# Will this change to a Trainium2 kernel pass its check?

The kernel runs 3 model parts in a row (pythia410, gru, glmedge) on the 8 cores of one Trainium2 chip. It is written with Tile and Bass and kept as a source tree under src/, which a build step joins into one file. The check builds it, runs it in the instruction-level simulator with the race detector on, and compares the outputs with a reference. The source before the change passes.

## The change

~~~diff
--- a/src/common/weave.py
+++ b/src/common/weave.py
@@ -2,7 +2,8 @@
     for s in stages:
         for _ in s:
             pass
-def play(chains, order):
-    for letter in order.replace(" ", ""):
-        next(chains[letter], None)
+def play(chains, *lines):
+    for letter in "".join(lines).replace(" ", ""):
+        if next(chains[letter], None) is None:
+            raise ValueError(f"no piece of {letter} is left")
 
--- a/src/gru/config.py
+++ b/src/gru/config.py
@@ -1,6 +1,7 @@
 from src.common.names import ALL
 STEPS, B, KT = 8, 64, 8
-GROUPS = ((0, 1), (1, 3), (3, 5), (5, 6), (6, 8))
+GROUPS = ((0, 1), (1, 3), (3, 5), (5, 8))
+MOST = 192
 EPS = 1e-5
 N = "gru_"
 def spec():
--- a/src/gru/loads.py
+++ b/src/gru/loads.py
@@ -1,6 +1,6 @@
 from src.common.names import P, bass
 def vectors(v, stream, i, pid):
-    for name in ("g_m", "b_m", "b_mup", "b_o", "b_mdown"):
+    for name in ("g_m", "b_m", "b_mup", "b_o"):
         v.load(stream, "g_" + name, i[name][:])
     for g in range(3):
         v.load(stream, f"g_b_in{g}", i["b_in"][bass.ds(pid * P + g * 1024, P)])
@@ -11,6 +11,7 @@
         src = i[k].rearrange("(k p) c -> p k c", p=P)
         setattr(m, w + "_in", [stream.load(getattr(m, w)[:, :, g, :], src[:, :, bass.ds(pid * P + g * 1024, P)]) for g in range(3)])
 def mlp(m, stream, i):
+    m.brow_in = stream.load(m.brow[:], i["b_mdown"].rearrange("(o p) -> o p", o=1))
     m.wo_in, m.wup_in, m.wdn_in = (stream.pieces(w[:], i[k].rearrange("(k p) c -> p k c", p=P), 1, n)
                                    for w, k, n in ((m.wo, "w_o", 1), (m.wup, "w_mup", 2), (m.wdn, "w_mdown", 2)))
 
--- a/src/gru/mlp.py
+++ b/src/gru/mlp.py
@@ -1,80 +1,89 @@
 from src.common.names import ACT, ALU, P
 from src.common.norms import rsqrt
-from src.common.pe import chain
+from src.common.pe import chain, turn
 from src.gru.config import B, EPS, KT
 def project(L, m, v, ring, X, odd, s0, s1):
-    pe, dve, n = L.pe, L.dve, (s1 - s0) * B
+    pe, dve, n, cols = L.pe, L.dve, (s1 - s0) * B, slice(s0 * B, s1 * B)
     bank = ring.take(pe)
     pe.wait(m.h_in[s1], *m.wo_in)
-    out = bank.f32(s1 - s0, B)
-    done = pe.mark(chain(pe, out, [(m.wo[:, i, :], m.hT[:, s0 + 1:s1 + 1, i, :]) for i in range(KT)]))
-    dve.wait(done, v.ready, m.x1b_sent)
-    x, x1 = odd.rearrange("p c t -> p (c t)")[:, s0 * B:s1 * B], m.x1[:, s0 * B:s1 * B]
-    a = dve.mark(dve.eng.scalar_tensor_tensor(m.x1b[:, 0:n], bank.f32(n), v.f32("g_b_o"), x, op0=ALU.add, op1=ALU.add))
+    done = pe.mark(chain(pe, bank.f32(s1 - s0, B), [(m.wo[:, i, :], m.hT[:, s0 + 1:s1 + 1, i, :]) for i in range(KT)]))
+    x, x1 = odd.rearrange("p c t -> p (c t)")[:, cols], m.rs[:, 0, 0:n]
+    dve.wait(done, v.ready)
+    a = dve.mark(dve.eng.scalar_tensor_tensor(m.x1h[:, cols], bank.f32(n), v.f32("g_b_o"), x, op0=ALU.add, op1=ALU.add))
     b = dve.mark(dve.eng.scalar_tensor_tensor(x1, bank.f32(n), v.f32("g_b_o"), x, op0=ALU.add, op1=ALU.add))
     bank.free = (b,)
-    m.turn += 1
-    m.xa_in, m.x1b_sent = X.x1.gather(m.xa[:, m.turn % 2, :, 0:n], m.x1b[:, 0:n], "R p t -> S p R t", a)
+    dve.wait(b)
+    m.x1_in[s0] = dve.mark(dve.eng.tensor_tensor(m.x1l[:, cols], x1, m.x1h[:, cols], op=ALU.subtract))
+    m.xa_in, _ = X.x1.gather(m.xa[:, :, 0:n], m.x1h[:, cols], "R p t -> S p R t", a)
     yield 8 * (0.004 + n * 0.00047)
-def norm(L, m, k, ring, s0, s1):
+def center(L, m, k, ring, s0, s1):
     pe, act, dve, n = L.pe, L.act, L.dve, (s1 - s0) * B
     bank = ring.take(pe)
     pe.wait(m.xa_in, k.ready)
-    xa = m.xa[:, m.turn % 2, :, 0:n]
-    a = pe.mark(chain(pe, bank.f32(n), [(k.avg[:], xa[:, i, :]) for i in range(KT)]))
-    c, sq = m.cc[:, :, 0:n], m.sq[:, :, 0:n]
+    a = pe.mark(chain(pe, bank.f32(n), [(k.avg[:], m.xa[:, i, 0:n]) for i in range(KT)]))
     dve.wait(a)
-    a = dve.mark(dve.eng.tensor_tensor(c, xa, bank.f32(n).unsqueeze(1).to_broadcast([P, KT, n]), op=ALU.subtract))
-    bank.free = (a,)
-    act.wait(a)
-    b = act.mark(act.eng.square(sq, c))
+    m.c_in = []
+    for half in (slice(0, KT // 2), slice(KT // 2, KT)):
+        c = m.cc[:, half, 0:n]
+        m.c_in.append(dve.mark(dve.eng.tensor_tensor(c, m.xa[:, half, 0:n], bank.f32(n).unsqueeze(1).to_broadcast([P, KT // 2, n]), op=ALU.subtract)))
+        act.wait(m.c_in[-1])
+        m.sq_in = act.mark(act.eng.square(m.sq[:, half, 0:n], c))
+    bank.free = (m.c_in[-1],)
     yield 8 * (0.004 + n * 0.00047)
+def widen(L, m, k, ring, X, s0, s1):
+    pe, act, dve, n = L.pe, L.act, L.dve, (s1 - s0) * B
     bank = ring.take(pe)
-    pe.wait(b)
-    b = pe.mark(chain(pe, bank.f32(n), [(k.avg[:], m.sq[:, i, 0:n]) for i in range(KT)]))
-    dve.wait(b)
-    read, r = rsqrt(dve, dve, m.rs[:, 2, 0:n], bank.f32(n), EPS, [m.rs[:, i, 0:n] for i in range(3)])
-    bank.free = (read,)
-    dve.wait(r)
-    m.norm_in = dve.mark(dve.eng.tensor_tensor(sq, c, m.rs[:, 2, 0:n].unsqueeze(1).to_broadcast([P, KT, n]), op=ALU.mult))
-    yield 8 * (0.004 + n * 0.00047)
-def widen(L, m, ring, X, s0, s1):
-    pe, act, n = L.pe, L.act, (s1 - s0) * B
-    bank = ring.take(pe)
-    pe.wait(m.norm_in, m.wup_ready)
+    pe.wait(*m.c_in, m.wup_ready)
     out = bank.f32(2, n)
     for u in range(2):
-        ins = chain(pe, out[:, u, :], [(m.wup[:, i, u * P:(u + 1) * P], m.sq[:, i, 0:n]) for i in range(KT)])
-    a = pe.mark(ins)
+        ins = chain(pe, out[:, u, :], [(m.wup[:, i, u * P:(u + 1) * P], m.cc[:, i, 0:n]) for i in range(KT)])
+    done = pe.mark(ins)
+    yield 16 * (0.004 + n * 0.00047)
+    other = ring.take(pe)
+    pe.wait(m.sq_in)
+    a = pe.mark(chain(pe, other.f32(n), [(k.avg[:], m.sq[:, i, 0:n]) for i in range(KT)]))
+    dve.wait(a)
+    read, r = rsqrt(dve, dve, m.rs[:, 2, 0:n], other.f32(n), EPS, [m.rs[:, i, 0:n] for i in range(3)])
+    other.free = (read,)
+    dve.wait(r, done)
+    a = dve.mark(dve.eng.tensor_tensor(out, out, m.rs[:, 2, 0:n].unsqueeze(1).to_broadcast([P, 2, n]), op=ALU.mult))
     act.wait(a, m.hid_sent)
     for u in range(2):
-        ins = act.eng.activation(m.hid[:, u, 0:n], out[:, u, :], ACT.Relu, bias=m.bup[:, u:u + 1])
+        ins = act.eng.activation(m.hid[:, u * n:u * n + n], out[:, u, :], ACT.Relu, bias=m.bup[:, u:u + 1])
     a = act.mark(ins)
     bank.free = (a,)
-    m.hg_turn = 1 - m.hg_turn
-    m.hg_in, m.hid_sent = X.hid.gather(m.hg[:, m.hg_turn, :, :, 0:n], m.hid[:, :, 0:n], "R p u t -> S p R u t", a)
-    yield 16 * (0.004 + n * 0.00047)
-def narrow(L, m, v, k, ring, X, Q, y1d, yg, s0, s1):
-    pe, act, dve, n = L.pe, L.act, L.dve, (s1 - s0) * B
+    m.hg_in, m.hid_sent = X.hid.gather(m.hg[:, :, 0:2 * n], m.hid[:, 0:2 * n], "R p x -> S p R x", a)
+    yield 8 * (0.004 + n * 0.00047)
+def narrow(L, m, k, ring, X, Q, y1d, s0, s1):
+    pe, act, n = L.pe, L.act, (s1 - s0) * B
+    blocks = [(at, min(P, n - at)) for at in range(0, n, P)]
     bank = ring.take(pe)
-    pe.wait(m.hg_in, *m.wdn_in)
-    hg = m.hg[:, m.hg_turn]
-    a = pe.mark(chain(pe, bank.f32(n), [(m.wdn[:, i, :], hg[:, i // 2, i % 2, 0:n]) for i in range(2 * KT)]))
-    dve.wait(a, m.yg_sent, *m.y1b_read)
-    y = dve.mark(dve.eng.scalar_tensor_tensor(m.y1b[:, 0:n], bank.f32(n), v.f32("g_b_mdown"), m.x1[:, s0 * B:s1 * B], op0=ALU.add, op1=ALU.add))
-    bank.free = (y,)
-    if s0 == 0:
-        m.yg_in, m.yg_sent = X.yg.gather(yg, m.y1b[:, 0:48], "R p t -> S p R t", y)
-    yield 16 * (0.004 + n * 0.00047)
+    out = [bank.f32(2, P)[0:rows, j, :] for j, (_, rows) in enumerate(blocks)]
+    pe.wait(m.x1_in[s0], m.brow_in, k.ready, *m.wdn_in)
+    for j, (at, rows) in enumerate(blocks):
+        t = slice(s0 * B + at, s0 * B + at + rows)
+        chain(pe, out[j], [(k.ones[0:1, 0:rows], m.brow[:]), (m.x1h[:, t], k.ident[:]), (m.x1l[:, t], k.ident[:])], first=(j == 0), last=False)
+    pe.wait(m.hg_in)
+    for j, (at, rows) in reversed(list(enumerate(blocks))):
+        a = pe.mark(chain(pe, out[j], [(m.hg[:, i // 2, i % 2 * n + at:i % 2 * n + at + rows], m.wdn[:, i, :]) for i in range(2 * KT)], first=False, last=(j == 0)))
+    act.wait(a, *m.rows_sent)
+    for j, (_, rows) in enumerate(blocks):
+        m.y1_in = act.mark(act.eng.copy(m.rows[0:rows, j, :], out[j]))
+    bank.free = (m.y1_in,)
+    m.rows_sent = []
+    for j, (at, rows) in enumerate(blocks):
+        dst, src = y1d[at:at + rows, :].rearrange("p (r c) -> p r c", c=P), m.rows[0:rows, j, :]
+        m.rows_sent += [Q.store(dst[:, 0, :], src, m.y1_in), X.first.send(("y1", "y1b")[j], lambda rank, dst=dst: dst[:, rank, :], src, m.y1_in)]
+    yield len(blocks) * 16 * 0.066
+def first(L, m, k, ring, X, yg):
+    pe, dve = L.pe, L.dve
     bank = ring.take(pe)
-    pe.wait(y)
-    out = bank.t[:, :].bitcast(m.y1b.dtype)[0:n, 0:P]
-    b = pe.mark(pe.eng.transpose(out, m.y1b[:, 0:n], k.ident[:]))
-    m.y1b_read = (b,)
-    act.wait(b, *m.rows_sent)
-    r = act.mark(act.eng.copy(m.rows[0:n, :], out))
-    bank.free = (r,)
-    dst = y1d.rearrange("p (r c) -> p r c", c=P)
-    m.rows_sent = Q.store(dst[:, 0, :], m.rows[0:n, :], r), X.first.send("y1", lambda rank: dst[:, rank, :], m.rows[0:n, :], r)
+    pe.wait(m.y1_in)
+    a = pe.mark(turn(pe, bank.bf16(m.rows.dtype, B), m.rows[0:B, 0, :], k.ident))
+    dve.wait(a)
+    a = dve.mark(dve.eng.tensor_copy(m.yT[:], bank.bf16(m.rows.dtype, 48)))
+    bank.free = (a,)
+    m.yg_in, _ = X.yg.gather(yg, m.yT[:], "R p t -> S p R t", a)
+    m.rows_sent.append(a)
     yield 0.07
 
--- a/src/gru/plan.py
+++ b/src/gru/plan.py
@@ -1,19 +1,18 @@
 from types import SimpleNamespace
 from src.common.names import BF16, CORES, F32, P
-from src.gru.config import B, KT, STEPS
+from src.gru.config import B, KT, MOST, STEPS
 def table():
     gates = [(k, (P, B), F32) for k in ("rb", "nt", "z", "u", "v", "w", "state")]
     return [("win", (P, KT, 3, P), BF16), ("wbk", (P, KT, 3, P), BF16), ("wo", (P, KT, P), BF16), ("wup", (P, KT, 2 * P), BF16),
             ("wdn", (P, 2 * KT, P), BF16), ("bcol", (P, 3, B), BF16), ("h0", (B, 9, P), BF16), ("hT", (P, STEPS + 1, KT, B), BF16),
             ("th", (P, 2 * B), F32), ("mine", (P, 2, B), BF16), *gates, ("bup", (P, 2), F32),
-            ("x1", (P, STEPS * B), F32), ("x1b", (P, P), BF16), ("xa", (P, 2, KT, P), BF16), ("cc", (P, KT, P), BF16),
-            ("sq", (P, KT, P), BF16), ("rs", (P, 3, P), F32), ("hid", (P, 2, P), BF16), ("hg", (P, 2, CORES, 2, P), BF16),
-            ("y1b", (P, P), BF16), ("rows", (P, P), BF16)]
+            ("x1h", (P, STEPS * B), BF16), ("x1l", (P, STEPS * B), BF16), ("xa", (P, KT, MOST), BF16), ("cc", (P, KT, MOST), BF16),
+            ("sq", (P, KT, MOST), BF16), ("rs", (P, 3, MOST), F32), ("hid", (P, 2 * MOST), BF16), ("hg", (P, CORES, 2 * MOST), BF16),
+            ("brow", (1, P), BF16), ("yT", (P, 48), BF16), ("rows", (P, 2, P), BF16)]
 def place(arena, at):
     t, end = arena.table("g", table(), at)
     m = SimpleNamespace(**t)
     m.bank_free, m.sent, m.state_in, m.th_free, m.h_in = [None] * 2, [None] * 2, None, None, {}
-    m.x1b_sent = m.hid_sent = m.yg_sent = None
-    m.rows_sent, m.y1b_read, m.turn, m.hg_turn = (), (), 0, 0
+    m.hid_sent, m.rows_sent, m.x1_in = None, (), {}
     return m, end
 
--- a/src/main.py
+++ b/src/main.py
@@ -49,7 +49,7 @@
 def start(tc, w):
     w.L = L = Lanes(tc)
     w.S, w.Q = Stream(tc, L.sp, "w", 16), Stream(tc, L.act, "v", 12)
-    w.X = SimpleNamespace(**{n: Channel(tc, L, n, d) for n, d in CHANNELS.items()}, first=ToFirst(tc, L, "first", 2, ("y0", "y1", "y2")))
+    w.X = SimpleNamespace(**{n: Channel(tc, L, n, d) for n, d in CHANNELS.items()}, first=ToFirst(tc, L, "first", len(schedule.ORDER), ("y0", "y1", "y1b", "y2")))
     w.v = Vectors(w.k)
     w.hello = hello(tc, L)
     w.k.ready = consts.make(L, w.k)
@@ -76,6 +76,7 @@
             done[fin, 5] = touched(tc.nc, before, tensors)
             done[rows_in, 2] = touched(tc.nc, before, (*w.y0d, *w.y1d, w.y2d))
         with tc.If(w.pid == 0):
-            for d in rows:
-                tc.nc.sync.dma_start(out=w.rows_of[d.name], in_=d[:, :], max_dma_last_dim=512 if more else 4096)
+            for n, d in enumerate(rows):
+                queue = tc.nc.sync if more or n % 2 == 0 else tc.nc.scalar
+                queue.dma_start(out=w.rows_of[d.name], in_=d[:, :], max_dma_last_dim=512 if more else 4096)
 
--- a/src/pythia410/attend.py
+++ b/src/pythia410/attend.py
@@ -44,7 +44,7 @@
             jn = min(4, t + 1 - j0)
             bank = ring.take(pe)
             s = bank.f32(jn, P)
-            pe.wait(m.nm_in[t], m.ones_in)
+            pe.wait(m.nm_in[t], m.pick_in)
             for j in range(j0, j0 + jn):
                 ins = pe.eng.matmul(s[:, j - j0, :], m.qk[0:66, 2 + h, j * P:(j + 1) * P], m.qk[0:66, h, ts], start=True, stop=(j != t))
                 if j == t:
--- a/src/pythia410/ln.py
+++ b/src/pythia410/ln.py
@@ -30,7 +30,9 @@
         m.xs_in[c] = act.mark(act.eng.copy(m.xs[:, c], tx[:, :, 32 * i:32 * i + 32]))
     bank.free = (m.xs_in[c],)
     yield 0.3
-def warm(L, k, ring):
+def warm(L, m, k, ring):
+    L.act.wait(k.ready)
+    L.act.eng.sqrt(m.mx[:, 0, 0, 0:1], k.ones[:, 0:1])
     bank = ring.take(L.pe)
     L.pe.wait(k.ready)
     for _ in range(12):
--- a/src/pythia410/loads.py
+++ b/src/pythia410/loads.py
@@ -1,10 +1,11 @@
 from src.common.names import P, bass
 from src.pythia410.config import CH
-def vectors(m, stream, i):
-    cols = (("g_a", 0, 8), ("b_a", 8, 8), ("g_m", 16, 8), ("b_m", 24, 8), ("b_up", 32, 4), ("b_o", 36, 1), ("b_down", 37, 1))
-    m.vec_in = [stream.load(m.vecb[:, at:at + n], i[name].rearrange("(p k) -> p k", p=P)) for name, at, n in cols]
-def small(m, stream, i):
+def vectors(m, stream, i, part):
+    cols = ((("g_a", 0, 8), ("b_a", 8, 8)), (("g_m", 16, 8), ("b_m", 24, 8), ("b_up", 32, 4), ("b_o", 36, 1), ("b_down", 37, 1)))[part]
+    m.vec_in[part] = [stream.load(m.vecb[:, at:at + n], i[name].rearrange("(p k) -> p k", p=P)) for name, at, n in cols]
+def biases(m, stream, i):
     m.brow_in = [stream.load(m.brow[:, a, :], i[k].rearrange("(o p) -> o p", o=1)) for a, k in enumerate(("b_q", "b_k", "b_v"))]
+def angles(m, stream, i):
     m.csr_in = [stream.load(m.csr[:, a, :], i[k].rearrange("(t p) n -> t (p n)", p=P)) for a, k in enumerate(("cos", "sin"))]
 def tokens(m, streams, i, pid, j):
     x = i["x"].rearrange("(c q) d -> c q d", q=CH)
--- a/src/pythia410/plan.py
+++ b/src/pythia410/plan.py
@@ -21,7 +21,7 @@
         b[name] = arena.place("p_" + name, (P, 2, D), BF16, at=arena.at("p_pT") + 4096 * n, life=(0, 0))
     m = SimpleNamespace(**f, **b)
     m.xT = [m.xT0, m.xT1]
-    m.xh_done, m.x_in, m.xs_in, m.land_in, m.xT_in, m.xT_done = {}, {}, {}, {}, {}, {}
+    m.xh_done, m.x_in, m.xs_in, m.land_in, m.xT_in, m.xT_done, m.vec_in = {}, {}, {}, {}, {}, {}, {}
     m.qb_free, m.qk_in, m.v_in, m.nm_in, m.nm_free, m.pT_in, m.pT_free = [None] * 2, {}, {}, {}, [None] * 2, {}, [None] * 4
     m.mix_free, m.mixT_in, m.mixT_free, m.xb_free, m.hid_in, m.hid_free = [None] * 2, {}, [None] * 2, [None] * 2, {}, [None] * 2
     m.part_in, m.part_sent, m.mix_in, m.recv_in, m.y_read, m.rows_sent, m.xg_in = {}, None, {}, {}, None, (), {}
--- a/src/pythia410/prepare.py
+++ b/src/pythia410/prepare.py
@@ -3,13 +3,11 @@
 from src.common.pe import chain, turn
 from src.pythia410.config import KT, NT, T
 def constants(L, m, k):
-    g = L.pool.eng
-    a = L.pool.mark(g.memset(m.va[:, :, :, 64:65], 1.0))
-    L.pool.wait(k.ready, a)
-    L.pool.wait(L.pool.mark(g.memset(m.qk[64:66, 2:4, :], 1.0)))
-    m.ones_in = L.pool.mark(g.affine_select(m.qk[64:66, 2:4, :], m.qk[64:66, 2:4, :], pattern=[[-1, 2], [0, T]],
-                                            compare_op=ALU.is_equal, fill=0.0, base=0, channel_multiplier=1))
-    L.pool.wait(m.ones_in)
+    m.ones_in = L.pool.mark(L.pool.eng.memset(m.va[:, :, :, 64:65], 1.0))
+    L.act.wait(k.ready)
+    for h in range(2):
+        ins = L.act.eng.copy(m.qk[64:66, 2 + h, :], k.ident[64:66, 64 + h:65 + h].to_broadcast([2, T]))
+    m.pick_in = L.act.mark(ins)
 def angles(L, m, k, ring):
     pe, dve = L.pe, L.dve
     bank = ring.take(pe)
@@ -24,29 +22,31 @@
     bank.free = (m.cs_in,)
 def qkv(L, m, k, ring):
     pe, dve = L.pe, L.dve
-    dve.wait(*m.vec_in)
-    m.vec_ready = dve.mark(dve.eng.tensor_copy(m.vec[:], m.vecb[:]))
+    dve.wait(*m.vec_in[0])
+    ready = dve.mark(dve.eng.tensor_copy(m.vec[:, 0:16], m.vecb[:, 0:16]))
     bank = ring.take(pe)
-    pe.wait(k.ready, *m.vec_in, *m.wqkv_in, *m.brow_in)
+    pe.wait(k.ready, *m.vec_in[0], *m.wqkv_in, *m.brow_in)
     out = bank.f32(3, P)
     chain(pe, out, [(m.vecb[:, 8 + j:9 + j].to_broadcast([P, P]), m.wqkv[:, :, j, :]) for j in range(KT)], last=False)
     a = pe.mark(chain(pe, out, [(k.ones[0:1, :], m.brow[:])], first=False))
-    m.wqkv_ready = fold(dve, [m.wqkv[:, :, j, :] for j in range(KT)], m.vec[:, 0:KT], a, m.vec_ready)
+    m.wqkv_ready = fold(dve, [m.wqkv[:, :, j, :] for j in range(KT)], m.vec[:, 0:KT], a, ready)
     m.bqkv_in = dve.mark(dve.eng.tensor_copy(m.bqkv[:].rearrange("p a e -> p (a e)"), bank.f32(384)))
     bank.free = (m.bqkv_in,)
 def up(L, m, ring):
     pe, dve = L.pe, L.dve
+    dve.wait(*m.vec_in[1])
+    ready = dve.mark(dve.eng.tensor_copy(m.vec[:, 16:38], m.vecb[:, 16:38]))
     bank = ring.take(pe)
-    pe.wait(*m.wup_in)
+    pe.wait(*m.vec_in[1], *m.wup_in)
     out = bank.f32(4)
     for h in range(4):
         ins = chain(pe, out[:, h:h + 1], [(m.wup[:, j, h:512:4], m.vecb[:, 24 + j:25 + j]) for j in range(KT)])
     a = pe.mark(ins)
-    dve.wait(a, m.vec_ready)
+    dve.wait(a, ready)
     b = dve.mark(dve.eng.tensor_tensor(m.bup[:], out, m.vec[:, 32:36], op=ALU.add))
     dve.eng.tensor_tensor(m.bout[:], m.vec[:, 36:37], m.vec[:, 37:38], op=ALU.add)
     bank.free = (b,)
     dve.wait(b)
     dve.eng.tensor_scalar(m.bup[:], m.bup[:], 0.5, None, op0=ALU.mult)
-    m.wup_ready = fold(dve, [m.wup[:, j, :] for j in range(KT)], m.vec[:, 16:16 + KT], a, m.vec_ready)
+    m.wup_ready = fold(dve, [m.wup[:, j, :] for j in range(KT)], m.vec[:, 16:16 + KT], a, ready)
 
--- a/src/schedule.py
+++ b/src/schedule.py
@@ -19,11 +19,13 @@
     L, S, Q, k, p, ring = w.L, w.S, w.Q, w.k, w.p, w.ring
     loads.tokens(p, (S, Q), w.pi, w.pid, 0)
     loads.tokens(p, (S,), w.pi, w.pid, 1)
-    loads.qkv_weights(p, S, w.pi)
+    loads.vectors(p, S, w.pi, 0)
+    loads.biases(p, S, w.pi)
+    loads.qkv_weights(p, Q, w.pi)
     loads.up_weights(p, S, w.pi)
-    loads.vectors(p, Q, w.pi)
-    loads.small(p, Q, w.pi)
-    warm(L, k, ring)
+    loads.vectors(p, S, w.pi, 1)
+    loads.angles(p, S, w.pi)
+    warm(L, p, k, ring)
     run(norm(L, p, k, ring, w.X, 0))
     send(p, w.X, 0)
 def prepares(w):
@@ -38,9 +40,10 @@
     yield 0.0
 def others(w):
     L, k, v, g, e = w.L, w.k, w.v, w.g, w.e
-    e_prepare.tables(L, e)
     g_loads.vectors(v, w.S, w.gi, w.pid)
     e_loads.vectors(v, w.S, w.ei)
+    yield 0.0
+    e_prepare.tables(L, e)
     e_loads.angles(e, w.S, w.ei)
     yield 0.0
     v.turn(L, w.ring.take(L.pe), k.ident, k.ready)
@@ -51,9 +54,9 @@
     yield from spread(L, p, 0)
     for c in range(5):
         yield from qkv(L, p, k, ring, c)
+        yield from up(L, p, ring, c)
         if c < 4:
             yield from spread(L, p, c + 1)
-        yield from up(L, p, ring, c)
         for t in (2 * c, 2 * c + 1):
             yield from attend.peaks(L, p, k, ring, t)
 def backs(w):
@@ -77,15 +80,14 @@
         for s in (2 * c, 2 * c + 1):
             yield from steps.step(w.L, w.g, w.X, s)
 def gru_rows(w):
-    L, g, ring = w.L, w.g, w.ring
+    L, g, k, ring = w.L, w.g, w.k, w.ring
     for n, (s0, s1) in enumerate(GROUPS):
-        if n != 3:
-            yield from g_mlp.project(L, g, w.v, ring, w.X, w.p.odd, s0, s1)
-        yield from g_mlp.norm(L, g, w.k, ring, s0, s1)
-        yield from g_mlp.widen(L, g, ring, w.X, s0, s1)
-        if n == 2:
-            yield from g_mlp.project(L, g, w.v, ring, w.X, w.p.odd, *GROUPS[3])
-        yield from g_mlp.narrow(L, g, w.v, w.k, ring, w.X, w.Q, w.y1d[n], w.e.yg[:], s0, s1)
+        yield from g_mlp.project(L, g, w.v, ring, w.X, w.p.odd, s0, s1)
+        yield from g_mlp.center(L, g, k, ring, s0, s1)
+        yield from g_mlp.widen(L, g, k, ring, w.X, s0, s1)
+        yield from g_mlp.narrow(L, g, k, ring, w.X, w.Q, w.y1d[n], s0, s1)
+        if n == 0:
+            yield from g_mlp.first(L, g, k, ring, w.X, w.e.yg[:])
 def glm_keys(w):
     for q in range(6):
         yield from e_prepare.keys(w.L, w.e, w.k, w.ring, q)
@@ -107,38 +109,34 @@
     g_loads.recurrent(g, S, w.gi, w.pid)
     yield 0.0
     loads.columns(p, S, w.pi, w.pid)
-    for q in range(2):
-        e_loads.keys(e, S, w.ei, q)
-    yield 0.0
     g_loads.mlp(g, S, w.gi)
     yield 0.0
-    for q in range(2, 4):
-        e_loads.keys(e, S, w.ei, q)
-        yield 0.0
-    S.lane.wait(p.xg_in[1])
     e_loads.kv_weights(e, S, w.ei)
-    yield 0.0
     e_loads.values(e, S, w.ei)
     yield 0.0
-    for q in range(4, 6):
+    for q in range(6):
         e_loads.keys(e, S, w.ei, q)
-        yield 0.0
+        if q:
+            yield 0.0
     e_loads.q_weights(e, S, w.ei, p.xT_in[4], p.xT_done[3])
     yield 0.0
     e_loads.out_weights(e, S, w.ei, p.xT_done[4])
     yield 0.0
 ORDER = (
-    "PNPPFPFFLT TNLFFFFFFF OLFFFFFFB BBBBBBBFBB OBLFFFOFFB FFFBBBBBBB BBFFFBBBFB KBBBTBLFBF CBFFFBBBFB BBBBMFGFBG "
-    "KGGGCTFFFF FCFFFKBGBR BGFBBBFBGG LBBBBBGRBB GBFRFFBBFB BRBFGBBLBF FBKRLCGFFR RFCFFFBFGF BBRFGBGBLB RBBGBFFBBG "
-    "BFBBLGRBLF FFBBBBBRFB RBFBRBEGGR FECECFREFF EEFFERFFGE RFBGGFGGBC BRBRRBKBRB BBKGBREEGB E",
-    "RBRRBBEBBE BBBBRBBLBR BBBBEBEREC EECRR",
+    ("PNPPOFPTTFFLNLFF FFFF F FFFF",
+     "FLO BB F BBBB FF BBBB FFBFF F BBBBBBBBB",
+     "FFFF O F BB F L BBBB FF CT BBBB L FFBCFF BBBBBBBBB",
+     "GGGGG F FFFFFFFF FC BB FT GGR KL M BBBBBBBB FF KL BBBB R O FFBCRFFR GGGGG BBBBBBBBB R",
+     "F FFFFFFFF R GGR BB C BBBB KL BBBB KL BBBB GGGR GG BCR BBBBBBBBB R L"),
+    ("FF GG C FF C FFRRFFL GGGGG FFFFFF R FFFFFF R BB EKR GG EEK BBBBBB EEEEE BBBBBB R",),
+    ("R BBBB E B EE BBBB R E BBBBB R E R EE C EEE C R",),
 )
 def parts(w):
     chains = dict(P=prepares(w), N=norm(w.L, w.p, w.k, w.ring, w.X, 1), F=fronts(w), B=backs(w), C=close(w), T=late_sends(w), O=others(w), G=gru_steps(w), R=gru_rows(w),
                   M=g_prepare.mlp(w.L, w.g, w.v, w.ring), K=glm_keys(w), E=glm(w), L=later_loads(w))
+    rows = [*w.y0d[0:3], w.y1d[0]], [w.y0d[3], *w.y1d[1:3]], [w.y0d[4], w.y1d[3], w.y2d]
     begin(w)
-    play(chains, ORDER[0])
-    yield *w.y0d[0:4], *w.y1d[0:2]
-    play(chains, ORDER[1])
-    yield w.y0d[4], *w.y1d[2:5], w.y2d
+    for lines, done in zip(ORDER, rows, strict=True):
+        play(chains, *lines)
+        yield done
 
~~~

## Review

The change touches the gru, pythia410 and schedule files plus main.py and src/common/weave.py. src/main.py: how are the arena, the channels, the first-worker channel and the output rows set up, and in what order?

~~~text
$ cat -n src/main.py | sed -n '1,80p'
1	from contextlib import ExitStack
2	from types import SimpleNamespace
3	from src import schedule
4	from src.common import consts
5	from src.common.arena import SIZE, Arena
6	from src.common.banks import Ring, all_banks
7	from src.common.exchange import Channel, hello
8	from src.common.lanes import Lanes
9	from src.common.names import BF16, P
10	from src.common.point import ToFirst
11	from src.common.sections import close, lengths, touched
12	from src.common.stream import Stream
13	from src.common.vectors import Vectors
14	from src.common.vectors import table as vector_table
15	from src.glmedge import config as e_config
16	from src.glmedge import plan as e_plan
17	from src.gru import config as g_config
18	from src.gru import plan as g_plan
19	from src.pythia410 import config as p_config
20	from src.pythia410 import plan as p_plan
21	CHANNELS = dict(xhat=5, part=2, odd=4, state=2, x1=2, hid=2, yg=1, mix=1)
22	def input_shard_spec():
23	    return p_config.spec() | g_config.spec() | e_config.spec()
24	def tile_stack_pythia410_gru_glmedge_kernel(tc, ins, outs):
25	    nc = tc.nc
26	    w = SimpleNamespace(pid=nc.partition_id(), L=None)
27	    w.pi, w.gi, w.ei = ({n.removeprefix(c): a for n, a in ins.items() if n.startswith(c)} for c in (p_config.N, g_config.N, e_config.N))
28	    w.rows_of = {}
29	    w.y0d = [block(nc, w, 0, outs[0][256 * c:256 * c + 256, :]) for c in range(5)]
30	    w.y1d = [block(nc, w, 1, outs[1][64 * a:64 * b, :]) for a, b in g_config.GROUPS]
31	    w.y2d = block(nc, w, 2, outs[2][:, :])
32	    base = -(-nc.sbuf_base // 32) * 32
33	    with nc.sbuf_tensor("arena", [P, SIZE // 2], BF16), ExitStack() as stack:
34	        A = Arena(nc, base)
35	        fixed, at = A.table("k", consts.table() + vector_table(), 0)
36	        w.k = SimpleNamespace(**fixed)
37	        w.p, _, at = p_plan.place(A, at)
38	        w.g, at = g_plan.place(A, at)
39	        w.e, at = e_plan.place(A, at)
40	        print("arena end", at, "of", SIZE)
41	        banks = all_banks(nc, stack)
42	        w.ring, w.g.banks = Ring(banks[0:6]), banks[6:8]
43	        tensors = [r.t for r in banks] + [t for m in (w.k, w.p, w.g, w.e) for t in vars(m).values() if hasattr(t, "manual_sbuf_range")]
44	        store(tc, w, schedule.parts(w), tensors)
45	def block(nc, w, n, dst):
46	    d = nc.dram_tensor(f"rows_{len(w.rows_of)}_of_{n}", list(dst.shape), BF16)
47	    w.rows_of[d.name] = dst
48	    return d
49	def start(tc, w):
50	    w.L = L = Lanes(tc)
51	    w.S, w.Q = Stream(tc, L.sp, "w", 16), Stream(tc, L.act, "v", 12)
52	    w.X = SimpleNamespace(**{n: Channel(tc, L, n, d) for n, d in CHANNELS.items()}, first=ToFirst(tc, L, "first", 2, ("y0", "y1", "y2")))
53	    w.v = Vectors(w.k)
54	    w.hello = hello(tc, L)
55	    w.k.ready = consts.make(L, w.k)
56	def store(tc, w, parts, tensors):
57	    fin, rows_in, more = tc.alloc_semaphore("fin"), tc.alloc_semaphore("rows_in"), True
58	    while more:
59	        done, before = {}, lengths(tc.nc)
60	        with tc.tile_critical(done=done):
61	            if w.L is None:
62	                start(tc, w)
63	            rows = next(parts)
64	            more = not any(d is w.y2d for d in rows)
65	            close(w.L, fin)
66	            if not more:
67	                for n in CHANNELS:
68	                    getattr(w.X, n).settle(w.L.pool)
69	                w.L.pool.wait(*w.hello)
70	            w.L.sp.wait(*w.p.rows_sent, *w.g.rows_sent, *w.e.y2_sent)
71	            w.S.settle(w.L.sp)
72	            w.Q.settle(w.L.sp)
73	            w.L.sp.eng.nop().then_inc(rows_in, 1)
74	            w.X.first.settle()
75	            w.L.pool.eng.nop().then_inc(rows_in, 1)
76	            done[fin, 5] = touched(tc.nc, before, tensors)
77	            done[rows_in, 2] = touched(tc.nc, before, (*w.y0d, *w.y1d, w.y2d))
78	        with tc.If(w.pid == 0):
79	            for d in rows:
80	                tc.nc.sync.dma_start(out=w.rows_of[d.name], in_=d[:, :], max_dma_last_dim=512 if more else 4096)
~~~

main.py places the tables of k, p, g and e in order in one arena, and its lines 60-77 join sections through the semaphores fin and rows_in. src/common/exchange.py: how many sends of a channel may be outstanding?

~~~text
$ cat -n src/common/exchange.py | sed -n '1,24p'
1	class Channel:
2	    def __init__(self, tc, lanes, name, depth=2):
3	        self.pool, self.depth, self.k = lanes.pool, depth, 0
4	        self.arrive = [tc.alloc_semaphore(f"{name}_arrive{i}") for i in range(depth)]
5	        self.sent = [tc.alloc_semaphore(f"{name}_sent{i}") for i in range(depth)]
6	    def gather(self, dst, src, pattern, *after):
7	        return self._send(dst, src, dict(repeat=pattern), after)
8	    def swap(self, dst, src, pattern, *after):
9	        return self._send(dst, src, dict(rearrange=pattern), after)
10	    def _send(self, dst, src, how, after):
11	        g, (turn, i) = self.pool.eng, divmod(self.k, self.depth)
12	        self.k += 1
13	        self.pool.wait(*after)
14	        ins = g.remote_dma_broadcast_einops(dst, src, remote_sem=self.arrive[i], local_sem=self.sent[i], **how)
15	        return (self.arrive[i], 16 * (turn + 1)), (self.sent[i], g.remote_dma_broadcast_local_sem_inc * (turn + 1))
16	    def settle(self, lane):
17	        inc = self.pool.eng.remote_dma_broadcast_local_sem_inc
18	        for i in range(min(self.k, self.depth)):
19	            turns = (self.k - i - 1) // self.depth + 1
20	            lane.wait((self.sent[i], inc * turns), (self.arrive[i], 16 * turns))
21	def hello(tc, lanes):
22	    heard, told = tc.alloc_semaphore("hello"), tc.alloc_semaphore("hello_told")
23	    ins = lanes.pool.eng.remote_sem_update_broadcast(heard, told)
24	    return (heard, ins.ins.remote_sem_inc()), (told, ins.ins.local_sem_inc())
~~~

Channel gives each slot an arrival count of 16 per turn and returns the sent mark, while the new code drops the x1 and yg sent marks. The hazards are the va ones and the single-buffered xa and hg. How does src/schedule.py cut its chains into pieces, so that the letters of the new ORDER can be counted?

~~~text
$ cat -n src/schedule.py | sed -n '1,80p'
1	from src.common.weave import play, run
2	from src.glmedge import attend as e_attend
3	from src.glmedge import loads as e_loads
4	from src.glmedge import prepare as e_prepare
5	from src.glmedge import project as e_project
6	from src.glmedge.output import output
7	from src.gru import loads as g_loads
8	from src.gru import mlp as g_mlp
9	from src.gru import prepare as g_prepare
10	from src.gru import steps
11	from src.gru.config import GROUPS
12	from src.pythia410 import attend, loads, prepare
13	from src.pythia410.down import down
14	from src.pythia410.ln import norm, send, spread, warm
15	from src.pythia410.qkv import qkv
16	from src.pythia410.total import total
17	from src.pythia410.up import up
18	def begin(w):
19	    L, S, Q, k, p, ring = w.L, w.S, w.Q, w.k, w.p, w.ring
20	    loads.tokens(p, (S, Q), w.pi, w.pid, 0)
21	    loads.tokens(p, (S,), w.pi, w.pid, 1)
22	    loads.qkv_weights(p, S, w.pi)
23	    loads.up_weights(p, S, w.pi)
24	    loads.vectors(p, Q, w.pi)
25	    loads.small(p, Q, w.pi)
26	    warm(L, k, ring)
27	    run(norm(L, p, k, ring, w.X, 0))
28	    send(p, w.X, 0)
29	def prepares(w):
30	    L, k, p, ring = w.L, w.k, w.p, w.ring
31	    prepare.constants(L, p, k)
32	    yield 0.0
33	    prepare.qkv(L, p, k, ring)
34	    yield 0.0
35	    prepare.angles(L, p, k, ring)
36	    yield 0.0
37	    prepare.up(L, p, ring)
38	    yield 0.0
39	def others(w):
40	    L, k, v, g, e = w.L, w.k, w.v, w.g, w.e
41	    e_prepare.tables(L, e)
42	    g_loads.vectors(v, w.S, w.gi, w.pid)
43	    e_loads.vectors(v, w.S, w.ei)
44	    e_loads.angles(e, w.S, w.ei)
45	    yield 0.0
46	    v.turn(L, w.ring.take(L.pe), k.ident, k.ready)
47	    yield from g_prepare.state(L, g, v, k, w.ring)
48	    yield from e_prepare.rotation(L, e, k)
49	def fronts(w):
50	    L, p, k, ring = w.L, w.p, w.k, w.ring
51	    yield from spread(L, p, 0)
52	    for c in range(5):
53	        yield from qkv(L, p, k, ring, c)
54	        if c < 4:
55	            yield from spread(L, p, c + 1)
56	        yield from up(L, p, ring, c)
57	        for t in (2 * c, 2 * c + 1):
58	            yield from attend.peaks(L, p, k, ring, t)
59	def backs(w):
60	    L, p, k, ring = w.L, w.p, w.k, w.ring
61	    for c in range(5):
62	        for f in (attend.shift, attend.weights, attend.mix):
63	            for t in (2 * c, 2 * c + 1):
64	                yield from f(L, p, k, ring, t)
65	        yield from attend.turn_mix(L, p, k, ring, c)
66	        yield from down(L, p, ring, w.X, c)
67	def late_sends(w):
68	    for c in range(1, 5):
69	        send(w.p, w.X, c, w.p.recv_in[c - 3] if c > 2 else w.p.land_in[0])
70	        yield 0.0
71	def close(w):
72	    for c in range(5):
73	        yield from total(w.L, w.p, w.k, w.ring, w.X, w.Q, c, w.y0d)
74	def gru_steps(w):
75	    for c in range(4):
76	        yield from steps.drive(w.L, w.g, w.k, w.p.xg, w.p.xg_in, c)
77	        for s in (2 * c, 2 * c + 1):
78	            yield from steps.step(w.L, w.g, w.X, s)
79	def gru_rows(w):
80	    L, g, ring = w.L, w.g, w.ring
~~~

The new ORDER gives F 81, B 116, G 28, R 21, L 11, E 18, C 10, and nine B letters stand between the two widen pieces of group 1, where the new code holds a bank over a yield. banks.py: does Ring.take notice a bank still held?

~~~text
$ cat -n src/common/banks.py | sed -n '1,32p'
1	from src.common.names import F32, P
2	class Bank:
3	    def __init__(self, tensor):
4	        self.t, self.free = tensor, ()
5	    def f32(self, *shape):
6	        return self._view(self.t[:, :], shape)
7	    def bf16(self, dtype, *shape):
8	        return self._view(self.t[:, :].bitcast(dtype), shape)
9	    @staticmethod
10	    def _view(ap, shape):
11	        n = 1
12	        for k in shape:
13	            n *= k
14	        ap = ap[:, 0:n]
15	        if len(shape) == 1:
16	            return ap
17	        names = " ".join(f"d{i}" for i in range(len(shape)))
18	        return ap.rearrange(f"p ({names}) -> p {names}", **{f"d{i}": k for i, k in enumerate(shape)})
19	class Ring:
20	    def __init__(self, banks):
21	        self.banks, self.k = banks, 0
22	    def take(self, pe):
23	        for _ in self.banks:
24	            bank = self.banks[self.k % len(self.banks)]
25	            self.k += 1
26	            if bank.free is not None:
27	                pe.wait(*bank.free)
28	                bank.free = None
29	                return bank
30	        raise RuntimeError("every bank is held")
31	def all_banks(nc, stack):
32	    return [Bank(stack.enter_context(nc.psum_tensor(f"bank{k}", [P, 512], F32))) for k in range(8)]
~~~

Ring.take skips held banks and raises only if all six are held, so a bank kept over a yield is not overwritten. pe.py: how does chain set start and stop, and which part of ident does turn use?

~~~text
$ grep -rnE . src/common/pe.py
1:def chain(pe, out, pairs, first=True, last=True):
2:    for i, (w, x) in enumerate(pairs):
3:        ins = pe.eng.matmul(out, w, x, start=(first and i == 0), stop=(last and i == len(pairs) - 1))
4:    return ins
5:def turn(pe, out, in_, ident):
6:    n = in_.shape[0]
7:    return pe.eng.transpose(out, in_, ident[0:n, 0:n])
~~~

Chain sets start on its first matmul when first is true and stop on its last when last is true; the new narrow gives block j=1 no start of its own, a hazard of accumulating on stale PSUM. Do the docs say what region a start flag of one matmul resets?

~~~text
$ grep -rnE 'start=|start flag|zero region|pending.?zero|start_tensor|accumulation (group|flag)|`start`' docs
(library or docs, not printed)
~~~

The grep pointed to docs/trainium-docs/memories/02-psum.md lines 124 to 173: a start clears the write bits of the whole bank on the quadrants written, so the opening matmul of block 0 also covers block 1. Do lines 154 to 173 of that page accept the interleaved blocks?

~~~text
$ cat -n docs/trainium-docs/memories/02-psum.md | sed -n '154,173p'
(library or docs, not printed)
~~~

The pythia410 norm file, lines 1 to 46: how many pieces do norm and spread yield?

~~~text
$ cat -n src/pythia410/ln.py | sed -n '1,46p'
1	from src.common.names import ALU, BF16, P
2	from src.common.pe import turn
3	from src.pythia410.config import EPS, KT, D
4	def norm(L, m, k, ring, X, j):
5	    pe, act, dve = L.pe, L.act, L.dve
6	    e, n = dve.eng, (P, 32)[j]
7	    x = m.xin[0:n, j, :]
8	    dve.wait(*m.x_in[j])
9	    e.bn_stats(m.st[0:n, j, 0, :], x[:, 0:512])
10	    a = dve.mark(e.bn_stats(m.st[0:n, j, 1, :], x[:, 512:1024]))
11	    dve.wait(a)
12	    a = dve.mark(e.bn_aggr(m.mv[0:n, j, :], m.st[0:n, j].rearrange("p a s -> p (a s)")))
13	    dve.wait(a)
14	    a = dve.mark(e.tensor_scalar(m.rs[0:n, j:j + 1], m.mv[0:n, j, 1:2], EPS, None, op0=ALU.add))
15	    dve.wait(a)
16	    a = dve.mark(e.reciprocal(m.rs[0:n, j:j + 1], m.rs[0:n, j:j + 1]))
17	    act.wait(a)
18	    a = act.mark(act.eng.sqrt(m.rs[0:n, j:j + 1], m.rs[0:n, j:j + 1]))
19	    dve.wait(a)
20	    a = dve.mark(e.tensor_scalar(m.xh[0:n, j, :], x, m.mv[0:n, j, 0:1], m.rs[0:n, j:j + 1], op0=ALU.subtract, op1=ALU.mult))
21	    yield 0.0
22	    bank = ring.take(pe)
23	    pe.wait(a, k.ready)
24	    tx = bank.bf16(BF16, KT, n)
25	    for i in range(KT):
26	        ins = turn(pe, tx[:, i, :], m.xh[0:n, j, i:D:KT], k.ident)
27	    m.xh_done[j] = b = pe.mark(ins)
28	    act.wait(b)
29	    for i, c in enumerate(range(4) if j == 0 else (4,)):
30	        m.xs_in[c] = act.mark(act.eng.copy(m.xs[:, c], tx[:, :, 32 * i:32 * i + 32]))
31	    bank.free = (m.xs_in[c],)
32	    yield 0.3
33	def warm(L, k, ring):
34	    bank = ring.take(L.pe)
35	    L.pe.wait(k.ready)
36	    for _ in range(12):
37	        ins = L.pe.eng.matmul(bank.f32(4, P), k.ident[:], k.ones[:].unsqueeze(1).to_broadcast([P, 4, P]), start=True, stop=True)
38	    bank.free = (L.pe.mark(ins),)
39	def send(m, X, c, *after):
40	    m.land_in[c], _ = X.xhat.gather(m.land[:, c % 3], m.xs[:, c], "R p k t -> S p R k t", m.xs_in[c], *after)
41	def spread(L, m, c):
42	    dve = L.dve
43	    dve.wait(m.land_in[c], m.xT_done.get(c - 2))
44	    dst = m.xT[c % 2][:].rearrange("p k (r t) -> p r k t", t=32)
45	    m.xT_in[c] = dve.mark(dve.eng.tensor_copy(dst, m.land[:, c % 3]))
46	    yield 0.0
~~~

ln.py showed one piece per spread and two per norm. attend.py: where are nm_free, pT_free and mix_free set and waited, in which pieces?

~~~text
$ cat -n src/pythia410/attend.py | sed -n '6,85p'
6	    nk = (t + 1) * P
7	    n_c = -(-nk // 512)
8	    for h in range(2):
9	        for c in range(n_c):
10	            n = min(512, nk - c * 512)
11	            bank = ring.take(pe)
12	            s = bank.f32(n)
13	            pe.wait(m.qk_in[t])
14	            ins = pe.eng.matmul(s, m.qk[0:64, h, ts], m.qk[0:64, 2 + h, c * 512:c * 512 + n], start=True, stop=(c < n_c - 1))
15	            if c == n_c - 1:
16	                ins = pe.eng.matmul(s[:, n - P:n], k.ident[:], k.mask[:, 0, :], start=False, stop=True)
17	            a = pe.mark(ins)
18	            dve.wait(a, m.nm_free[j])
19	            if n_c == 1:
20	                b = dve.mark(dve.eng.tensor_reduce(m.nm[:, j, h:h + 1], s, axis=AX.X, op=ALU.max, negate=True))
21	            else:
22	                b = dve.mark(dve.eng.tensor_reduce(m.mx[:, j, h, c:c + 1], s, axis=AX.X, op=ALU.max))
23	            bank.free = (b,)
24	            if n_c > 1 and c == n_c - 1:
25	                dve.wait(b)
26	                b = dve.mark(dve.eng.tensor_reduce(m.nm[:, j, h:h + 1], m.mx[:, j, h, 0:n_c], axis=AX.X, op=ALU.max, negate=True))
27	            m.nm_in[t] = b
28	            yield 0.03 + n * 0.0005
29	def shift(L, m, k, ring, t):
30	    pe, act, j, ts = L.pe, L.act, t % 2, slice(t * P, (t + 1) * P)
31	    bank = ring.take(pe)
32	    pe.wait(m.nm_in[t])
33	    out = bank.bf16(BF16, P)[64:66, :]
34	    m.nm_free[j] = a = pe.mark(turn(pe, out, m.nm[:, j, :], k.ident))
35	    act.wait(a)
36	    m.nm_in[t] = act.mark(act.eng.copy(m.qk[64:66, 0:2, ts], out.unsqueeze(1).to_broadcast([2, 2, P])))
37	    bank.free = (m.nm_in[t],)
38	    yield 0.07
39	def weights(L, m, k, ring, t):
40	    pe, act, ts = L.pe, L.act, slice(t * P, (t + 1) * P)
41	    for h in range(2):
42	        slot = 2 * (t % 2) + h
43	        for j0 in range(0, t + 1, 4):
44	            jn = min(4, t + 1 - j0)
45	            bank = ring.take(pe)
46	            s = bank.f32(jn, P)
47	            pe.wait(m.nm_in[t], m.ones_in)
48	            for j in range(j0, j0 + jn):
49	                ins = pe.eng.matmul(s[:, j - j0, :], m.qk[0:66, 2 + h, j * P:(j + 1) * P], m.qk[0:66, h, ts], start=True, stop=(j != t))
50	                if j == t:
51	                    ins = pe.eng.matmul(s[:, j - j0, :], k.ident[:], k.mask[:, 1, :], start=False, stop=True)
52	            a = pe.mark(ins)
53	            act.wait(a, m.pT_free[slot], m.xh_done[0], m.xh_done[1])
54	            m.pT_in[slot] = act.mark(act.eng.activation(m.pT[:, slot, j0:j0 + jn, :], s, ACT.Exp, scale=SCALE))
55	            bank.free = (m.pT_in[slot],)
56	            yield 0.06 * jn
57	def mix(L, m, k, ring, t):
58	    pe, dve, r = L.pe, L.dve, t % 2
59	    bank = ring.take(pe)
60	    o = bank.f32(2, 65)
61	    for h in range(2):
62	        slot = 2 * r + h
63	        pe.wait(m.pT_in[slot], m.v_in[t], m.ones_in)
64	        for j in range(t + 1):
65	            ins = pe.eng.matmul(o[:, h, :], m.pT[:, slot, j, :], m.va[:, j, h, :], start=(j == 0), stop=(j == t))
66	        m.pT_free[slot] = a = pe.mark(ins)
67	        if h == 0:
68	            yield 0.055 * (t + 1)
69	    dve.wait(a)
70	    b = dve.mark(dve.eng.reciprocal(m.rc[:, r, :], o[:, :, 64]))
71	    dve.wait(b, m.mix_free[r])
72	    b = dve.mark(dve.eng.tensor_tensor(m.mix[:, r], o[:, :, 0:64], m.rc[:, r, :].unsqueeze(2).to_broadcast([P, 2, 64]), op=ALU.mult))
73	    bank.free = (b,)
74	    m.mix_in[t] = b
75	    yield 0.055 * (t + 1)
76	def turn_mix(L, m, k, ring, c):
77	    pe, dve = L.pe, L.dve
78	    bank = ring.take(pe)
79	    out = bank.bf16(BF16, 2, P)
80	    for j in range(2):
81	        pe.wait(m.mix_in[2 * c + j])
82	        ins = turn(pe, out[:, j, :], m.mix[:, j].rearrange("p h e -> p (h e)"), k.ident)
83	    m.mix_free = [pe.mark(ins)] * 2
84	    dve.wait(m.mix_free[0], m.mixT_free[c % 2])
85	    m.mixT_in[c] = dve.mark(dve.eng.tensor_copy(m.mixT[:, c % 2, :], out.rearrange("p j t -> p (j t)")))
~~~

attend.py line 65 reads va behind the wait for m.ones_in at line 63, and line 22 writes mx on the vector engine; the new sqrt in warm also writes mx. Attend showed two pieces of mix per token tile and matched marks; drive of chunk 2 (the fifteenth G) now comes between the fifth and sixth C. total.py: in which of its two pieces are xg_in, odd and rows_sent set?

~~~text
$ cat -n src/pythia410/total.py | sed -n '1,34p'
1	from src.common.names import ACT, ALU, BF16, CORES, P
2	from src.common.pe import turn
3	from src.pythia410.config import CH
4	def total(L, m, k, ring, X, Q, c, y0d):
5	    pe, act, dve = L.pe, L.act, L.dve
6	    bank = ring.take(pe)
7	    s = bank.f32(CH)
8	    pe.wait(m.xc_in, m.recv_in[c])
9	    for j in range(2):
10	        pe.eng.matmul(s[:, j * P:(j + 1) * P], m.xc[:, 2 * c + j, :], k.ident[:], start=(j == 0), stop=False)
11	    for i in range(CORES):
12	        ins = pe.eng.matmul(s, k.ident[:], m.recv[:, i, :], start=False, stop=(i == CORES - 1))
13	    a = pe.mark(ins)
14	    if c < 4:
15	        dve.wait(a)
16	        o = dve.mark(dve.eng.tensor_scalar(m.odd[:, c, :], s[:, 1:CH:2], m.bout[:], None, op0=ALU.add))
17	        m.xg_in[c], m.odd_sent = X.odd.gather(m.xg[:, :, c * P:(c + 1) * P], m.odd[:, c, :], "R p t -> S p R t", o)
18	        act.wait(o)
19	    act.wait(a, m.y_read)
20	    y = act.mark(act.eng.activation(m.y0T[:], s, ACT.Identity, bias=m.bout[:]))
21	    bank.free = (y,)
22	    yield 1.1
23	    bank = ring.take(pe)
24	    pe.wait(y)
25	    out = bank.bf16(BF16, 2, P)
26	    for j in range(2):
27	        ins = turn(pe, out[:, j, :], m.y0T[:, j * P:(j + 1) * P], k.ident)
28	    m.y_read = b = pe.mark(ins)
29	    act.wait(b, *m.rows_sent)
30	    r = act.mark(act.eng.copy(m.rowsT[:], out))
31	    bank.free = (r,)
32	    dst = y0d[c].rearrange("(j p) (r c) -> p j r c", p=P, c=P)
33	    m.rows_sent = Q.store(dst[:, :, 0, :], m.rowsT[:], r), X.first.send("y0", lambda rank: dst[:, :, rank, :], m.rowsT[:], r)
34	    yield 0.13
~~~

total.py sets xg_in in its first piece, so drive of chunk 2 finds it. up.py: how many pieces does it yield, and where is xT_done set relative to its last piece?

~~~text
$ cat -n src/pythia410/up.py | sed -n '1,34p'
1	from math import pi, sqrt
2	from src.common.names import ACT, ALU
3	from src.common.pe import chain
4	from src.pythia410.config import CH, KT
5	A = sqrt(2 / pi)
6	def up(L, m, ring, c):
7	    pe, act, dve = L.pe, L.act, L.dve
8	    for hh in range(2):
9	        bank = ring.take(pe)
10	        s = bank.f32(2, CH)
11	        pe.wait(m.xT_in[c], m.wup_ready)
12	        for a in range(2):
13	            h = 2 * hh + a
14	            ins = chain(pe, s[:, a, :], [(m.wup[:, i, h:512:4], m.xT[c % 2][:, i, :]) for i in range(KT)])
15	            if a == 0:
16	                yield 1.0
17	        done = pe.mark(ins)
18	        m.xT_done[c] = done
19	        y, q, t = m.xb[:, hh], m.sq[:, hh], m.tn[:, hh]
20	        act.wait(done, m.xb_free[hh])
21	        for f, o in ((ACT.Identity, y), (ACT.Square, q)):
22	            for a in range(2):
23	                ins = act.eng.activation(o[:, a, :], s[:, a, :], f, bias=m.bup[:, 2 * hh + a:2 * hh + a + 1], scale=0.5)
24	        e = act.mark(ins)
25	        bank.free = (e,)
26	        dve.wait(e)
27	        x = dve.mark(dve.eng.tensor_scalar(q, q, 8 * 0.044715 * A, 2 * A, op0=ALU.mult, op1=ALU.add))
28	        dve.wait(x)
29	        x = dve.mark(dve.eng.tensor_tensor(q, q, y, op=ALU.mult))
30	        act.wait(x)
31	        x = act.mark(act.eng.activation(t, q, ACT.Tanh))
32	        dve.wait(x, m.hid_free[c % 2])
33	        m.xb_free[hh] = m.hid_in[c] = dve.mark(dve.eng.scalar_tensor_tensor(m.hid[:, c % 2, 2 * hh:2 * hh + 2, :], t, 1.0, y, op0=ALU.add, op1=ALU.mult))
34	        yield 1.0
~~~

qkv.py: how many pieces are there, and does it mark xT reads?

~~~text
$ cat -n src/pythia410/qkv.py | sed -n '1,32p'
1	from src.common.names import ALU, BF16, P
2	from src.common.pe import chain, turn
3	from src.pythia410.config import KT
4	from src.pythia410.rope import rope
5	def qkv(L, m, k, ring, c):
6	    pe, act, dve = L.pe, L.act, L.dve
7	    add, ready = dve.eng.tensor_tensor, []
8	    for j in range(2):
9	        t = 2 * c + j
10	        bank = ring.take(pe)
11	        pe.wait(m.xT_in[c], m.wqkv_ready)
12	        a = pe.mark(chain(pe, bank.f32(3, P), [(m.xT[c % 2][:, i, j * P:(j + 1) * P], m.wqkv[:, :, i, :]) for i in range(KT)]))
13	        s = bank.f32(6, 64)
14	        dve.wait(a, m.qb_free[j], m.bqkv_in)
15	        r = dve.mark(add(m.fr[:, j], s[:, 0:4, 0:16], m.bqkv[:, 0:4, 0:16], op=ALU.add))
16	        q = dve.mark(add(m.qb[:, j, :, 16:64], s[:, 0:4, 16:64], m.bqkv[:, 0:4, 16:64], op=ALU.add))
17	        m.v_in[t] = dve.mark(add(m.va[:, t, :, 0:64], s[:, 4:6, :], m.bqkv[:, 4:6, :], op=ALU.add))
18	        bank.free = (m.v_in[t],)
19	        ready.append((q, rope(L.pool, m, t, j, r)))
20	        yield 1.5
21	    for j in range(2):
22	        t = 2 * c + j
23	        bank = ring.take(pe)
24	        pe.wait(*ready[j])
25	        tq = bank.bf16(BF16, 4, P)
26	        for i in range(4):
27	            ins = turn(pe, tq[0:64, i, :], m.qb[:, j, i, :], k.ident)
28	        m.qb_free[j] = b = pe.mark(ins)
29	        act.wait(b)
30	        m.qk_in[t] = act.mark(act.eng.copy(m.qk[0:64, :, t * P:(t + 1) * P], tq[0:64]))
31	        bank.free = (m.qk_in[t],)
32	        yield 0.25
~~~

up and qkv give four pieces each, so F is 81 in all. How done counts repeat in a third section, and scalar rows under tc.If, stay open. The bodies of gru steps, glmedge project, attend and output, and norms.rsqrt are open too. What does the check say of the changed kernel?

## Verdict

1. The change merges GRU rows into four groups, makes xa and hg single, writes rows straight from PSUM, reorders ORDER into three sections and makes play strict.
2. Before, xa and hg alternated by turn. Now a core sends x1 of the next group after its PE passed narrow, which waits hg_in from all cores, each sent behind its reads of xa. The next hid send likewise waits xa_in, which every core sends after reading hg. The hazard of xa and hg is closed.
3. Narrow's block 1 has no start; by 02-psum.md lines 124-129 a start on TRN2 clears the write bits of the whole bank on the 32-partition quadrants that its matmul writes. Block 0 has 128 rows in the one group with a block 1, so its start reaches the quadrants of block 1; the last matmul of block 0 carries the only stop. That hazard is closed.
4. Widen holds a bank over a yield; banks.py lines 23-30 skip held banks. The hazard of overwrites is closed.
5. va ones: attend.py line 63 still waits ones_in; pick_in guards qk. The sqrt into mx is ordered by ln.py lines 17-19. rows_sent guards rows, with the DVE mark from first.
6. ORDER plays F 81, R 21, C 10, matching the pieces read. xg_in is set in total's first piece (line 17); xT_done[4] comes before out_weights.
7. Open: a third tile_critical with the same semaphores, the scalar queue under tc.If, exact G and E pieces. This weighs most, but two sections already reuse fin and rows_in, so it likely passes.

Forecast: passes.

## The check

~~~text
tile_stack_pythia410_gru_glmedge.py: 40 modules, 1341 lines
Relative error of output 0 in the simulator: 3.752e-03
Relative error of output 1 in the simulator: 4.984e-03
Relative error of output 2 in the simulator: 5.965e-03
1 passed
~~~

## What the pass rests on

The check passed: relative errors 3.752e-03, 4.984e-03 and 5.965e-03. The open points did not fire, though a pass does not show why. The single hg rests on project following narrow in gru_rows. What exact lines and letters of src/schedule.py set that order?

~~~text
$ cat -n src/schedule.py | sed -n '82,142p'
82	def gru_rows(w):
83	    L, g, k, ring = w.L, w.g, w.k, w.ring
84	    for n, (s0, s1) in enumerate(GROUPS):
85	        yield from g_mlp.project(L, g, w.v, ring, w.X, w.p.odd, s0, s1)
86	        yield from g_mlp.center(L, g, k, ring, s0, s1)
87	        yield from g_mlp.widen(L, g, k, ring, w.X, s0, s1)
88	        yield from g_mlp.narrow(L, g, k, ring, w.X, w.Q, w.y1d[n], s0, s1)
89	        if n == 0:
90	            yield from g_mlp.first(L, g, k, ring, w.X, w.e.yg[:])
91	def glm_keys(w):
92	    for q in range(6):
93	        yield from e_prepare.keys(w.L, w.e, w.k, w.ring, q)
94	def glm(w):
95	    L, e, k, ring = w.L, w.e, w.k, w.ring
96	    yield from e_project.rms(L, e, w.v, k, ring, w.pid, w.g.yg_in)
97	    yield from e_project.project(L, e, ring)
98	    yield from e_project.rotate(L, e, k, ring)
99	    yield from e_attend.scores(L, e, k, ring)
100	    yield from e_attend.soft(L, e, k, ring)
101	    yield from e_attend.mix(L, e, ring, w.X)
102	    yield from output(L, e, k, ring, w.X, w.Q, w.pid, w.y2d)
103	def later_loads(w):
104	    S, p, g, e = w.S, w.p, w.g, w.e
105	    S.longest, S.ahead = 512, 3
106	    S.lane.wait(p.land_in[0])
107	    loads.down_weights(p, S, w.pi)
108	    yield 0.0
109	    g_loads.recurrent(g, S, w.gi, w.pid)
110	    yield 0.0
111	    loads.columns(p, S, w.pi, w.pid)
112	    g_loads.mlp(g, S, w.gi)
113	    yield 0.0
114	    e_loads.kv_weights(e, S, w.ei)
115	    e_loads.values(e, S, w.ei)
116	    yield 0.0
117	    for q in range(6):
118	        e_loads.keys(e, S, w.ei, q)
119	        if q:
120	            yield 0.0
121	    e_loads.q_weights(e, S, w.ei, p.xT_in[4], p.xT_done[3])
122	    yield 0.0
123	    e_loads.out_weights(e, S, w.ei, p.xT_done[4])
124	    yield 0.0
125	ORDER = (
126	    ("PNPPOFPTTFFLNLFF FFFF F FFFF",
127	     "FLO BB F BBBB FF BBBB FFBFF F BBBBBBBBB",
128	     "FFFF O F BB F L BBBB FF CT BBBB L FFBCFF BBBBBBBBB",
129	     "GGGGG F FFFFFFFF FC BB FT GGR KL M BBBBBBBB FF KL BBBB R O FFBCRFFR GGGGG BBBBBBBBB R",
130	     "F FFFFFFFF R GGR BB C BBBB KL BBBB KL BBBB GGGR GG BCR BBBBBBBBB R L"),
131	    ("FF GG C FF C FFRRFFL GGGGG FFFFFF R FFFFFF R BB EKR GG EEK BBBBBB EEEEE BBBBBB R",),
132	    ("R BBBB E B EE BBBB R E BBBBB R E R EE C EEE C R",),
133	)
134	def parts(w):
135	    chains = dict(P=prepares(w), N=norm(w.L, w.p, w.k, w.ring, w.X, 1), F=fronts(w), B=backs(w), C=close(w), T=late_sends(w), O=others(w), G=gru_steps(w), R=gru_rows(w),
136	                  M=g_prepare.mlp(w.L, w.g, w.v, w.ring), K=glm_keys(w), E=glm(w), L=later_loads(w))
137	    rows = [*w.y0d[0:3], w.y1d[0]], [w.y0d[3], *w.y1d[1:3]], [w.y0d[4], w.y1d[3], w.y2d]
138	    begin(w)
139	    for lines, done in zip(ORDER, rows, strict=True):
140	        play(chains, *lines)
141	        yield done
~~~

steps.py: where is h_in set, and which arrivals does it name?

~~~text
$ cat -n src/gru/steps.py | sed -n '1,40p'
1	from src.common.names import ACT, ALU
2	from src.gru.config import B, KT
3	def drive(L, m, k, xg, xg_in, c):
4	    pe, bank = L.pe, m.banks[c % 2]
5	    pe.wait(xg_in[c], m.bank_free[c % 2], m.bcol_in, *m.win_in, k.ready)
6	    n = 2 * B
7	    bias = m.bcol[:].unsqueeze(2).to_broadcast([128, 3, 2, B])
8	    pe.eng.matmul(bank.f32(3, 2, B), k.ident[:], bias, start=True, stop=False)
9	    for g in range(3):
10	        for i in range(KT):
11	            pe.eng.matmul(bank.f32(4, n)[:, g, :], m.win[:, i, g, :], xg[:, i, c * n:(c + 1) * n], start=False, stop=(g == 2 and i == KT - 1))
12	        yield 0.6
13	def step(L, m, X, s):
14	    pe, act, dve = L.pe, L.act, L.dve
15	    c, e, q = s // 2, dve.eng, m.banks[s // 2 % 2].f32(4, 2, B)[:, :, s % 2, :]
16	    pe.wait(m.h_in[s], *m.wbk_in)
17	    for g in range(3):
18	        for i in range(KT):
19	            ins = pe.eng.matmul(q[:, (0, 1, 3)[g], :], m.wbk[:, i, g, :], m.hT[:, s, i, :], start=False, stop=False, skip_group_check=True)
20	    done = pe.mark(ins)
21	    yield 0.8
22	    act.wait(done, m.th_free)
23	    t = act.mark(act.eng.activation(m.th[:].rearrange("p (a b) -> p a b", a=2), q[:, 0:2, :], ACT.Tanh, scale=0.5))
24	    dve.wait(t)
25	    a = dve.mark(e.scalar_tensor_tensor(m.rb[:], m.th[:, 0:B], 1.0, q[:, 3, :], op0=ALU.add, op1=ALU.mult))
26	    dve.wait(a)
27	    m.bank_free[c % 2] = a = dve.mark(e.scalar_tensor_tensor(m.rb[:], m.rb[:], 0.5, q[:, 2, :], op0=ALU.mult, op1=ALU.add))
28	    act.wait(a)
29	    n = act.mark(act.eng.activation(m.nt[:], m.rb[:], ACT.Tanh))
30	    z = dve.mark(e.tensor_scalar(m.z[:], m.th[:, B:2 * B], 0.5, 0.5, op0=ALU.mult, op1=ALU.add))
31	    dve.wait(z)
32	    m.th_free = dve.mark(e.tensor_scalar(m.u[:], m.z[:], -1.0, 1.0, op0=ALU.mult, op1=ALU.add))
33	    v = dve.mark(e.tensor_tensor(m.v[:], m.z[:], m.state[:], op=ALU.mult))
34	    dve.wait(n, m.th_free)
35	    w = dve.mark(e.tensor_tensor(m.w[:], m.nt[:], m.u[:], op=ALU.mult))
36	    dve.wait(w, v, m.sent[s % 2])
37	    out = dve.mark(e.tensor_tensor(m.mine[:, s % 2, :], m.w[:], m.v[:], op=ALU.add))
38	    dve.mark(e.tensor_tensor(m.state[:], m.w[:], m.v[:], op=ALU.add))
39	    m.h_in[s + 1], m.sent[s % 2] = X.state.gather(m.hT[:, s + 1], m.mine[:, s % 2, :], "R p t -> S p R t", out)
40	    yield 0.0
~~~

Which glmedge pieces send to or wait for other cores, since such a wait in the last section could order hg without the project of group 3?

~~~text
$ grep -rnE 'yield|X\.|mixg_in|def |_in\)|mixg' src/glmedge
src/glmedge/config.py:5:def spec():
src/glmedge/output.py:4:def output(L, m, k, ring, X, Q, pid, y2d):
src/glmedge/output.py:8:    pe.wait(m.mixg_in, *m.wo_in)
src/glmedge/output.py:10:        pairs = [(m.wo[:, i, c * P:(c + 1) * P], m.mixg[:, 2 * (i // G):2 * (i // G) + 2, (i % G) * B:(i % G + 1) * B]) for i in range(KT)]
src/glmedge/output.py:12:        yield 0.5
src/glmedge/output.py:27:    m.y2_sent = Q.store(dst[:, 0, :], m.y2b[:], a), X.first.send("y2", lambda rank: dst[:, rank, :], m.y2b[:], a)
src/glmedge/output.py:28:    yield 0.1
src/glmedge/project.py:5:def rms(L, m, v, k, ring, pid, yg_in):
src/glmedge/project.py:7:    act.wait(yg_in)
src/glmedge/project.py:21:    yield 0.3
src/glmedge/project.py:22:def project(L, m, ring):
src/glmedge/project.py:28:        pe.wait(m.h_in, *(m.wkv_in if c > 3 else m.wq_in))
src/glmedge/project.py:30:        yield 0.45
src/glmedge/project.py:31:    dve.wait(a, m.rs_in)
src/glmedge/project.py:34:    yield 0.0
src/glmedge/project.py:35:def rotate(L, m, k, ring):
src/glmedge/project.py:38:    pe.wait(m.qkv_in, m.rt_in)
src/glmedge/project.py:50:    yield 0.15
src/glmedge/plan.py:5:def early():
src/glmedge/plan.py:13:def place(arena, at):
src/glmedge/plan.py:15:    u, _ = arena.table("e", [("sT", (P, 2, BG), F32), ("p", (BG, 257), F32), ("pb", (BG, 257), BF16), ("mixg", (P, CORES, BG), BF16)],
src/glmedge/prepare.py:4:def tables(L, m):
src/glmedge/prepare.py:11:    pool.wait(m.swap_in)
src/glmedge/prepare.py:15:    pool.wait(m.sel_in)
src/glmedge/prepare.py:16:def rotation(L, m, k):
src/glmedge/prepare.py:26:    yield 0.0
src/glmedge/prepare.py:27:def keys(L, m, k, ring, q):
src/glmedge/prepare.py:39:    yield 0.5
src/glmedge/loads.py:2:def vectors(v, stream, i):
src/glmedge/loads.py:4:def angles(m, stream, i):
src/glmedge/loads.py:7:def keys(m, stream, i, q):
src/glmedge/loads.py:10:def values(m, stream, i):
src/glmedge/loads.py:13:def kv_weights(m, stream, i):
src/glmedge/loads.py:16:def q_weights(m, stream, i, *free):
src/glmedge/loads.py:19:def out_weights(m, stream, i, *free):
src/glmedge/attend.py:5:def scores(L, m, k, ring):
src/glmedge/attend.py:7:    dve.wait(m.qT_in, m.kn_in)
src/glmedge/attend.py:11:    pe.wait(m.qT_in, *m.kT_in)
src/glmedge/attend.py:16:            yield 0.7
src/glmedge/attend.py:21:    yield 0.7
(51 lines in all)
~~~

steps.py line 39 sends h_in from a vector write after earlier center reads, so xa stays ordered by h_in; hg has no such cover. output.py line 8 waits for mixg. Where do scores, soft and mix yield, and does that wait fall after the hid send of group 3?

~~~text
$ grep -rnE 'yield|X\.|def |for .* in ' src/glmedge/attend.py
5:def scores(L, m, k, ring):
12:    for b in range(B):
13:        for j in range(2):
16:            yield 0.7
21:    yield 0.7
25:    for j in range(2):
28:    yield 0.7
29:def soft(L, m, k, ring):
33:    a = dve.mark(e.tensor_reduce(m.mx[:, 0:1], s, axis=AX.X, op=ALU.max, negate=True))
48:    for j in range(2):
55:    yield 0.3
56:def mix(L, m, ring, X):
62:    for b in range(B):
63:        for j in range(2):
66:            yield 0.7
71:    m.mixg_in, m.mixb_sent = X.mix.gather(m.mixg[:], m.mixb[:].rearrange("p g b -> p (g b)"), "R p x -> S p R x", a)
72:    yield 0.7
~~~

How does output.py cut its pieces, since the wait for mixg at its line 8 must stand after the second widen piece of group 3 for hg to be left unordered?

~~~text
$ grep -rnE 'yield|for .* in |wait|def ' src/glmedge/output.py
4:def output(L, m, k, ring, X, Q, pid, y2d):
8:    pe.wait(m.mixg_in, *m.wo_in)
9:    for c in range(2):
10:        pairs = [(m.wo[:, i, c * P:(c + 1) * P], m.mixg[:, 2 * (i // G):2 * (i // G) + 2, (i % G) * B:(i % G + 1) * B]) for i in range(KT)]
12:        yield 0.5
13:    dve.wait(a)
18:    pe.wait(y)
20:    for c in range(2):
23:    act.wait(a)
28:    yield 0.1
~~~

output.py yields three pieces, so its wait for mixg at line 8 falls to the last three E letters, after the second widen piece of group 3. The patch plays project of group 3 before narrow of group 2 and moves one R into the second section. Does the race detector then find hg unordered?

The single hg is safe because gru_rows plays project of the next group behind narrow of the last: a peer sends x1 after its PE has read hg, and the hid send into hg waits for that x1 from all cores. With project of group 3 ahead of narrow of group 2, x1 no longer tells that hg was read. xa stays ordered through h_in. The remote write into hg and the PE reads of narrow of group 2 should race.

~~~diff
--- a/src/schedule.py
+++ b/src/schedule.py
@@ -82,9 +82,12 @@
 def gru_rows(w):
     L, g, k, ring = w.L, w.g, w.k, w.ring
     for n, (s0, s1) in enumerate(GROUPS):
-        yield from g_mlp.project(L, g, w.v, ring, w.X, w.p.odd, s0, s1)
+        if n != 3:
+            yield from g_mlp.project(L, g, w.v, ring, w.X, w.p.odd, s0, s1)
         yield from g_mlp.center(L, g, k, ring, s0, s1)
         yield from g_mlp.widen(L, g, k, ring, w.X, s0, s1)
+        if n == 2:
+            yield from g_mlp.project(L, g, w.v, ring, w.X, w.p.odd, *GROUPS[3])
         yield from g_mlp.narrow(L, g, k, ring, w.X, w.Q, w.y1d[n], s0, s1)
         if n == 0:
             yield from g_mlp.first(L, g, k, ring, w.X, w.e.yg[:])
@@ -128,8 +131,8 @@
      "FFFF O F BB F L BBBB FF CT BBBB L FFBCFF BBBBBBBBB",
      "GGGGG F FFFFFFFF FC BB FT GGR KL M BBBBBBBB FF KL BBBB R O FFBCRFFR GGGGG BBBBBBBBB R",
      "F FFFFFFFF R GGR BB C BBBB KL BBBB KL BBBB GGGR GG BCR BBBBBBBBB R L"),
-    ("FF GG C FF C FFRRFFL GGGGG FFFFFF R FFFFFF R BB EKR GG EEK BBBBBB EEEEE BBBBBB R",),
-    ("R BBBB E B EE BBBB R E BBBBB R E R EE C EEE C R",),
+    ("FF GG C FF C FFRRFFL GGGGG FFFFFF R FFFFFF R BB EKR GG EEK BBBBBB EEEEE BBBBBB RR",),
+    ("BBBB E B EE BBBB R E BBBBB R E R EE C EEE C R",),
 )
 def parts(w):
     chains = dict(P=prepares(w), N=norm(w.L, w.p, w.k, w.ring, w.X, 1), F=fronts(w), B=backs(w), C=close(w), T=late_sends(w), O=others(w), G=gru_steps(w), R=gru_rows(w),
~~~

A data race is likely: the build should succeed, and the race detector of the simulator should raise RaceCondition on g_hg, between the remote write of hid of group 3 and the PE reads of narrow of group 2.

~~~text
tile_stack_pythia410_gru_glmedge.py: 40 modules, 1344 lines
E   concourse.bass_interp.WorkerRaceCondition: Worker process crashed during simulation: 1 (exit code 1), 2 (exit code 1), 3 (exit code 1), 4 (exit code 1), 5 (exit code 1), 6 (exit code 1), 7 (exit code 1)
E   Worker 1 raised bass_rust.RaceCondition: Multi-core race on timed_kernel/g_hg_176: prior op issued by core 0, current op issued by core 1 (detected on core 0)
E   WRITE(timed_kernel/g_hg_176) without proper synchronization with prior op READ(timed_kernel/g_hg_176) which is core 0 PE instruction #1492, but this WRITE is only synchronized with core 0 PE instructions through #1486.
E   Prior Instruction I-10030 :  PE Matmult out=[dt.float32@bank2_set:[[512, 128], [1, 128]]] in=[dt.bfloat16@timed_kernel/g_wdn_155_set+256:[[2048, 128], [1, 128]], dt.bfloat16@timed_kernel/g_hg_176_set+384:[[3072, 128], [1, 128]]] start_tensor_calc=False stop_tensor_calc=False tile_size=(128, 128) tile_position=(0, 0)  layer=timed_kernel
E   Current Instruction I-11951 :  PL RemoteDMABroadcastHostgenTriggerAnt wait:S[lane_act]>=151 out=[dt.bfloat16@timed_kernel/g_hg_176_set:[[3072, 128], [1, 3072]]] in=[dt.bfloat16@timed_kernel/g_hid_175_set:[[384, 128], [1, 384]]] contiguous_bytes=768 remote_sem=167 remote_sem_name=hid_arrive1 local_sem_update=SyncUpdate(sync_type='semaphore', id=169, ant_name='hid_sent1', update_mode='sem-add-imm', update_value=16, update_reg=None) src_stride_d=0 src_stride_i=262144 src_stride_j=0 dst_stride_s=768 dst_stride_i=262144 dst_stride_j=0 dim_i=128 dim_j=1 dst_shared=False cce=0 cce_dtype=0 replica_group_size=8 port_peer_only=False  layer=timed_kernel
E   Prior READ AP: PhysicalAccessPattern(ap=[[3072, 128], [1, 128]], offset=384, dtype=dt.bfloat16, dynamic_ap_info=None, memref='timed_kernel/g_hg_176', memsetref='timed_kernel/g_hg_176_set', shape_register=None, bass_ap=None)
E   Current WRITE AP: PhysicalAccessPattern(ap=[[3072, 128], [1, 384]], offset=384, dtype=dt.bfloat16, dynamic_ap_info=None, memref='timed_kernel/g_hg_176', memsetref='timed_kernel/g_hg_176_set', shape_register=None, bass_ap=None)
E   Shadow view of prior READ:1076
E   Shadow view of current WRITE:1911
E   Prior Instruction Traceback:
E     File "test_sim_stack_pythia410_gru_glmedge.py", line 1161, in test_tile_stack_pythia410_gru_glmedge
E       _rtest()
E     File "test_sim_stack_pythia410_gru_glmedge.py", line 867, in test_tile_stack_pythia410_gru_glmedge
E       _ret = tile_stack_pythia410_gru_glmedge_kernel(tc, ins, outs)
E     File "src/main.py:44, in tile_stack_pythia410_gru_glmedge_kernel
E       store(tc, w, schedule__parts(w), tensors)
E     File "src/main.py:63, in store
E       rows = next(parts)
E     File "src/schedule.py:143, in schedule__parts
E       common_weave__play(chains, *lines)
E     File "src/common/weave.py:7, in common_weave__play
E       if next(chains[letter], None) is None:
E     File "src/schedule.py:91, in schedule__gru_rows
E       yield from gru_mlp__narrow(L, g, k, ring, w.X, w.Q, w.y1d[n], s0, s1)
E     File "src/gru/mlp.py:68, in gru_mlp__narrow
E       a = pe.mark(common_pe__chain(pe, out[j], [(m.hg[:, i // 2, i % 2 * n + at:i % 2 * n + at + rows], m.wdn[:, i, :]) for i in range(2 * gru_config__KT)], first=False, last=(j == 0)))
E     File "src/common/pe.py:3, in common_pe__chain
E       ins = pe.eng.matmul(out, w, x, start=(first and i == 0), stop=(last and i == len(pairs) - 1))
E   Current Instruction Traceback:
E     File "test_sim_stack_pythia410_gru_glmedge.py", line 1161, in test_tile_stack_pythia410_gru_glmedge
E       _rtest()
E     File "test_sim_stack_pythia410_gru_glmedge.py", line 867, in test_tile_stack_pythia410_gru_glmedge
E       _ret = tile_stack_pythia410_gru_glmedge_kernel(tc, ins, outs)
E     File "src/main.py:44, in tile_stack_pythia410_gru_glmedge_kernel
E       store(tc, w, schedule__parts(w), tensors)
E     File "src/main.py:63, in store
E       rows = next(parts)
E     File "src/schedule.py:143, in schedule__parts
E       common_weave__play(chains, *lines)
E     File "src/common/weave.py:7, in common_weave__play
...
E       ins = g.remote_dma_broadcast_einops(dst, src, remote_sem=self.arrive[i], local_sem=self.sent[i], **how)
E     File "concourse/bass.py", line 830, in remote_dma_broadcast_einops
E   (The other workers' errors are in this exception's `raised`, and on stderr.)
1 failed
~~~

## Why

The single hg is ordered in the change because gru_rows in src/schedule.py plays project of the next group behind narrow of the last. Each core's x1 gather then follows its PE reads of hg, and the next hid gather follows the wait for xa_in in center (src/gru/mlp.py). The broken run played project of group 3 ahead of narrow of group 2: RaceCondition named g_hg, a PE read on core 0 in narrow against core 1's remote write signalling hid_arrive1. That bears out the order for hg; no run isolates xa, the PSUM start of block 1 or the three sections.

Here, project of group 3 ahead of narrow of group 2 held with two alternating halves of hg in the source before, one hg held with each later project behind the preceding narrow, and one hg with that early project raced.

Read before the verdict: src/main.py:1-80, src/common/exchange.py:1-24, src/schedule.py:1-80, src/common/banks.py:1-32, docs/trainium-docs/memories/02-psum.md:154-173, src/pythia410/ln.py:1-46, src/pythia410/attend.py:6-85, src/pythia410/total.py:1-34, src/pythia410/up.py:1-34, src/pythia410/qkv.py:1-32.
